# Will this change to a Trainium2 kernel pass its check?

The kernel runs 3 model parts in a row (siglip, confl, internlm) on the 8 cores of one Trainium2 chip. It is written with Tile and Bass and kept as a source tree under src/, which a build step joins into one file. The check builds it, runs it in the instruction-level simulator with the race detector on, and compares the outputs with a reference. The source before the change passes.

## The change

~~~diff
--- a/src/common/plan.py
+++ b/src/common/plan.py
@@ -49,7 +49,7 @@
     yield chain(112096, 128480, ("v2", BF, 128, 32, 128), ("v3", BF, 128, 32, 128))
     yield chain(128480, 175584, ("cw_f1up", BF, 128, 8, 512), ("cw_f1down", BF, 128, 4, 1024), ("cw_qkv", BF, 128, 3, 8, 128), ("cw_o", BF, 128, 1, 1024),
                 ("cw_pw1", BF, 128, 2, 8, 128), ("cw_pw2", BF, 128, 1, 1024), ("cw_f2up", BF, 128, 8, 512), ("cw_f2down", BF, 128, 4, 1024))
-    yield chain(128480, 144864, ("iw_qkv", BF, 128, 16, 512))
+    yield chain(128480, 144864, ("iw_q", BF, 128, 16, 256), ("iw_k", BF, 128, 16, 128), ("iw_v", BF, 128, 16, 128))
     yield chain(144864, 153056, ("iw_o", BF, 128, 16, 256))
     yield chain(175584, SLAB, ("kTc", BF, 128, 128, 128))
     yield chain(191968, 208352, ("rowT", BF, 1, 2048), ("sg_qkv", BF, 128, 3, 9, 144))
--- a/src/confl/plan.py
+++ b/src/confl/plan.py
@@ -36,11 +36,11 @@
 def load_gated(nc, a, s, ins, pid):
     for i in range(2):
         src = rows(ins["confl_w_pw1"], 8)[:, :, bass.ds(pid * 128 + 1024 * i, 128)]
-        nc.scalar.dma_start(out=a["cw_pw1"][:, i, :, :], in_=src).then_inc(s.pw_in, 16)
+        nc.sync.dma_start(out=a["cw_pw1"][:, i, :, :], in_=src).then_inc(s.pw_in, 16)
 def norm_rows(nc, s, ins, rows):
     for i, n in enumerate(NORM):
         for j in range(2):
-            nc.gpsimd.dma_start(out=rows[2 * i + j, :], in_=ins["confl_" + ("g_", "b_")[j] + n]).then_inc(s.row_in, 16)
+            nc.sync.dma_start(out=rows[2 * i + j, :], in_=ins["confl_" + ("g_", "b_")[j] + n]).then_inc(s.row_in, 16)
 def norms(nc, a, s, rows):
     nc.sync.wait_ge(s.row_in, 160)
     for g in range(4):
--- a/src/internlm/plan.py
+++ b/src/internlm/plan.py
@@ -17,12 +17,11 @@
     c, lo = divmod(KB * first, VB)
     n = KB * (end - first)
     stream.load(eng, VAL[first], a[f"v{c}"][:, lo : lo + n, :], src[:, KB * first : KB * end, :])
-def weights(eng, a, stream, ins, which):
-    for i in which:
-        w, lo = ins[f"internlm_w_{'qkv'[i]}"], (0, 256, 384)[i]
+def weights(eng, a, stream, ins):
+    for i, n in enumerate("qkv"):
         for t in range(2):
-            out = a["iw_qkv"][:, 8 * t : 8 * t + 8, lo : lo + w.shape[1]]
-            stream.load(eng, W[2 * i + t], out, w[1024 * t : 1024 * t + 1024, :].rearrange("(p c) n -> p c n", c=8))
+            src = ins[f"internlm_w_{n}"][1024 * t : 1024 * t + 1024, :].rearrange("(p c) n -> p c n", c=8)
+            stream.load(eng, W[2 * i + t], a[f"iw_{n}"][:, 8 * t : 8 * t + 8, :], src)
 def last(eng, a, stream, ins):
     stream.load(eng, WO, a["iw_o"][:, :, :], ins["internlm_w_o"].rearrange("(k p) n -> p k n", p=128))
 
--- a/src/internlm/qkv.py
+++ b/src/internlm/qkv.py
@@ -11,12 +11,13 @@
     for i in range(3):
         v.wait_ge(*stream.at(plan.W[2 * i + t]))
     t and v.drain()
-    for c in range(K):
-        w, g = a["iw_qkv"][:, c, :], gains[:, c : c + 1]
-        if t:
-            x = v.scalar_tensor_tensor(w, a["iw_qkv"][:, K + c, :], g, w, ALU.mult, ALU.add)
-        else:
-            x = v.tensor_scalar(w, w, g, None, ALU.mult)
+    for part in (a["iw_q"], a["iw_k"], a["iw_v"]):
+        for c in range(K):
+            w, g = part[:, c, :], gains[:, c : c + 1]
+            if t:
+                x = v.scalar_tensor_tensor(w, part[:, K + c, :], g, w, ALU.mult, ALU.add)
+            else:
+                x = v.tensor_scalar(w, w, g, None, ALU.mult)
     x.then_inc(s.il_fold, 1)
 def project(nc, a, s, arrived):
     t = nc.tensor
@@ -24,8 +25,9 @@
     t.wait_ge(s.kt_act, 16)
     t.wait_ge(s.gat[1], ARRIVE * arrived)
     for m, (bank, lo) in enumerate(OUT):
+        part, first = ((a["iw_q"], 0), (a["iw_q"], B), (a["iw_k"], 0), (a["iw_v"], 0))[m]
         for c in range(K):
-            w = a["iw_qkv"][:, c, m * B : m * B + B]
+            w = part[:, c, first : first + B]
             x = t.matmul(a.bank[bank][:, lo : lo + B], w, tokens.tile(a["hall1"], c, 1), start=c == 0, stop=c == K - 1)
         m and x.then_inc(s.il_pe, 1)
     nc.scalar.wait_ge(s.il_pe, 4)
--- a/src/prologue.py
+++ b/src/prologue.py
@@ -4,7 +4,7 @@
 from src.internlm import plan as iplan
 from src.siglip import entry, qkv
 from src.siglip import plan as splan
-def first(nc, a, s, stream, ins, vs, vc, vt):
+def first(nc, a, s, stream, ins, vs, vc, vt, rows):
     pid = nc.scalar.partition_id()
     entry.load(nc, a, s, ins, pid)
     splan.vectors(vs, ins)
@@ -19,43 +19,58 @@
     vectors.load(nc.sync, vt, a["rowT"], s.vec_in3)
     vectors.load(nc.sync, vc, a["rowC"], s.vec_in2, slice(-cplan.PIDS))
     vectors.load(nc.scalar, vc, a["rowC"], s.vec_in2, slice(-cplan.PIDS, None))
-    here = nc.sync.partition_id() < 1
+    here = nc.sync.partition_id()
+    cplan.norm_rows(nc, s, ins, rows)
     nc.tensor.wait_ge(s.con_dve, 1)
     ps = a.f32(7, vs.w)
     vectors.columns(nc, a, vs, a["rowS"], ps, (s.vec_in, 16 * splan.FIRST), s.vec_pe, slice(0, 18))
     nc.vector.wait_ge(s.vec_pe, 1)
     nc.vector.tensor_copy(a["biasA"][:, :], ps[:, 0:9])
     nc.vector.tensor_copy(a["gainA"][:, :], ps[:, 9:18]).then_inc(s.col_dve, 1)
-    return pid, here
-def small(nc, a, s, stream, ins, rows):
+    return here
+def small(nc, a, s, stream, ins):
     for eng in (nc.scalar, nc.gpsimd):
         eng.wait_ge(s.gat[1], ARRIVE)
     splan.load_norm(nc, a, s, ins)
-    cplan.norm_rows(nc, s, ins, rows)
     splan.load_rows(nc, a, stream, ins)
     cplan.load_rows(nc, a, stream, ins)
-def bulk(nc, a, s, stream, ins, rows):
+def bulk(nc, a, s, stream, ins, rows, pid):
     wait = lambda sem, n: nc.sync.wait_ge(sem, ARRIVE * n)
     keys = lambda *r: iplan.keys(nc.sync, a, stream, ins, range(*r))
+    values = lambda *r: iplan.values(nc.sync, a, stream, ins, *r)
     wait(s.gat[1], 1)
     splan.load_rest(nc, a, s, stream, ins)
     cplan.load_first(nc, a, stream, ins)
     cplan.norms(nc, a, s, rows)
     nc.sync.wait_ge(s.vec_pe, 4)
     wait(s.gat[1], 2)
-    cplan.load(nc, a, stream, ins, cplan.WQ)
+    values(0, 2)
     wait(s.sct[0][1], 2)
     keys(0, 3)
     cplan.load(nc, a, stream, ins, cplan.WO)
     wait(s.sct[1][1], 2)
+    cplan.load(nc, a, stream, ins, cplan.WQ)
     keys(3, 5)
-    cplan.load(nc, a, stream, ins, cplan.PW2)
     wait(s.sct[0][1], 3)
     keys(5, 6)
+    cplan.load(nc, a, stream, ins, cplan.PW2)
     wait(s.gat[1], 4)
-    iplan.weights(nc.sync, a, stream, ins, range(3))
-    iplan.values(nc.sync, a, stream, ins, 0, 2)
+    cplan.load_gated(nc, a, s, ins, pid)
+    iplan.weights(nc.sync, a, stream, ins)
     keys(6, 7)
+    values(2, 3)
+    values(3, 4)
+    wait(s.gat[1], 5)
+    cplan.load_last(nc.sync, a, stream, ins, cplan.F2UP)
+    keys(7, 8)
+    wait(s.conv, 1)
+    cplan.load_last(nc.sync, a, stream, ins, cplan.F2DOWN)
+    wait(s.sct[1][1], 5)
+    iplan.last(nc.sync, a, stream, ins)
+    wait(s.sct[1][1], 6)
+    values(4, 6)
+    wait(s.gat[1], 7)
+    values(6, 8)
 def columns(nc, a, s, vs, vt, vc):
     ps = a.f32(7, vs.w)
     nc.tensor.wait_ge(s.col_dve, 1)
--- a/src/schedule.py
+++ b/src/schedule.py
@@ -10,7 +10,6 @@
 from src.confl import plan as cplan
 from src.confl import qkv as cqkv
 from src.internlm import keys, mix, scores, spread
-from src.internlm import plan as iplan
 from src.internlm import qkv as iqkv
 from src.siglip import attn as sattn
 from src.siglip import chain as schain
@@ -18,8 +17,7 @@
 from src.siglip import start
 ACT = mybir.ActivationFunctionType
 BF = mybir.dt.bfloat16
-def blocks(nc, a, s, stream, ins, pid, vs, vc, full):
-    act = nc.scalar
+def blocks(nc, a, s, stream, vs, vc, full):
     S, C = (lambda n: a["vecS"][:, vs.col[n] :]), (lambda n: a["vecC"][:, vc.col[n] :])
     C1 = lambda n: C(n)[:, 0:1]
     key = lambda c: keys.chunk(nc, a, s, stream, c, (4, 7))
@@ -72,7 +70,6 @@
     cqkv.project(nc, a, s, stream, 1, 4, C1)
     table(nc, a, ACT.Exp, 2)
     cqkv.rotate(nc, a, s, 1)
-    cplan.load_gated(nc, a, s, ins, pid)
     keep(1, 2)
     outputs.send(nc, s, s.yout0, *((full[0], a[f"y0_{h}"][:, :], h) for h in range(2)))
     attn.run(nc, a, s, stream, 8, 4, (32, 28, 4), 3)
@@ -90,9 +87,6 @@
     warm(nc, a, 5, 2)
     conv.glu(nc, a, s, stream, 0, 5, C1)
     warm(nc, a, 4, 2)
-    act.wait_ge(s.gat[1], ARRIVE * 5)
-    cplan.load_last(act, a, stream, ins, cplan.F2UP)
-    iplan.keys(act, a, stream, ins, (7,))
     conv.glu(nc, a, s, stream, 1, 5, C1)
     table(nc, a, ACT.Silu, 4)
     nc.tensor.wait_ge(s.kt_act, 6)
@@ -103,14 +97,10 @@
     for h in range(2):
         own.seed(nc, a, s, h, 4, 256)
     nc.tensor.wait_ge(s.kt_act, 10)
-    act.wait_ge(s.conv, ARRIVE)
-    cplan.load_last(act, a, stream, ins, cplan.F2DOWN)
     conv.norm(nc, a, s, C1)
     for j, h in enumerate((1, 0)):
         conv.project(nc, a, s, stream, h, (40 + 4 * j, 32 + 2 * j, 8 + 2 * j), {})
     nc.tensor.wait_ge(s.cv_dve, 4)
-    act.wait_ge(s.sct[1][1], ARRIVE * 5)
-    iplan.last(act, a, stream, ins)
     for h in (1, 0):
         got(h, 4, 1.0, True)
         go(h, 4, 3)
@@ -127,9 +117,6 @@
     down2(0, 1, {})
     own.seed(nc, a, s, 1, 5, 256)
     up2(1, 0, {2: lambda: got(1, 5, 0.5, True)})
-    act.wait_ge(s.sct[1][1], ARRIVE * 6)
-    for c in (2, 3):
-        iplan.values(act, a, stream, ins, c, c + 1)
     def last_norm():
         own.average(nc, a, s, 1, 5)
         chain.final(nc, a, s, 1, 5)
@@ -146,9 +133,6 @@
     for send in rest:
         send()
     mix.scatter(nc, a, s)
-    act.wait_ge(s.gat[1], ARRIVE * 7)
-    for c in (4, 6):
-        iplan.values(act, a, stream, ins, c, c + 2)
     warm(nc, a, 20, 0)
 def tail(nc, a, s, full):
     outputs.send(nc, s, s.yout1, (full[2], a["y1_1"][:, :], 0))
@@ -175,11 +159,11 @@
     norms = nc.dram_tensor("norms", [10, 1024], BF)
     done = {(s.fin, 1): [full[0][:, :]], (s.fin1, 1): [full[2][:, :]], (s.fin3, 1): [full[1][:, :]], (s.fin2, 1): a.listed(None, range(8)) + [norms[:, :]]}
     with tc.tile_critical(name="layers", done=done):
-        pid, here = prologue.first(nc, a, s, stream, ins, vs, vc, vt)
+        pid = prologue.first(nc, a, s, stream, ins, vs, vc, vt, norms[:, :])
         start.run(nc, a, s, stream, a["vecS"][:, vs.col["b_q"] :], lambda: prologue.columns(nc, a, s, vs, vt, vc),
-                  lambda: prologue.small(nc, a, s, stream, ins, norms[:, :]))
-        prologue.bulk(nc, a, s, stream, ins, norms[:, :])
-        blocks(nc, a, s, stream, ins, pid, vs, vc, full)
+                  lambda: prologue.small(nc, a, s, stream, ins))
+        prologue.bulk(nc, a, s, stream, ins, norms[:, :], pid)
+        blocks(nc, a, s, stream, vs, vc, full)
         tail(nc, a, s, full)
         nc.gpsimd.wait_ge(s.y_dve, 4)
         outputs.send(nc, s, s.yout2, (full[1], a["y1_0"][:, :], 0))
@@ -196,6 +180,6 @@
         outputs.arrived(nc.gpsimd, s.last, 1)
         nc.gpsimd.nop().then_inc(s.fin2, 1)
     for i in (0, 2, 1):
-        outputs.store(nc.sync, rows[i], full[i], here)
-    nc.sync.dma_start(out=outs[2][:, :], in_=a["y2all"][:, :, :].rearrange("p q w -> p (q w)"), cond=here)
+        outputs.store(nc.sync, rows[i], full[i], pid < 1)
+    nc.sync.dma_start(out=outs[2][:, :], in_=a["y2all"][:, :, :].rearrange("p q w -> p (q w)"), cond=pid < 1)
 
~~~

## Review

The change moves several loads to the sync queue, splits iw_qkv into three tensors and reorders bulk. This opens src/common/plan.py to learn which tensors share bytes with iw_q, iw_k, iw_v and the confl and internlm weights, and how a chain assigns offsets.

~~~text
$ cat -n src/common/plan.py | sed -n '1,80p'
1	from concourse import mybir
2	BF, F = mybir.dt.bfloat16, mybir.dt.float32
3	SLAB = 208896
4	def chain(o, end, *items):
5	    out = {}
6	    for name, dtype, *shape in items:
7	        n = 4 if dtype == F else 2
8	        for s in shape[1:]:
9	            n *= s
10	        out[name] = (o, shape, dtype)
11	        o += -(-n // 32) * 32
12	    assert o <= end, (items[0][0], o, end)
13	    return out
14	def constants():
15	    yield chain(0, 2176, ("ident", BF, 128, 128), ("sel", BF, 128, 2, 32), ("gsum", F, 128, 128), ("selg", BF, 4, 128),
16	                ("perm", BF, 128, 128), ("fold", F, 128, 32), ("ident32", F, 128, 128), ("junk", F, 128, 8), ("ones", F, 128, 1))
17	    yield chain(208352, 208896, ("ones1", F, 1, 128), ("eps", F, 1, 2, 2))
18	    yield chain(2176, 11072, ("biasA", BF, 128, 9), ("gainA", F, 128, 9), ("vecS", F, 128, 64),
19	                ("vecC", F, 128, 64), ("taps", F, 128, 17), ("brow", BF, 4, 8, 288), ("qkvb", F, 128, 6))
20	def owner():
21	    both = lambda name, dtype, n: ((name + "0", dtype, 128, n), (name + "1", dtype, 128, n))
22	    yield chain(11072, 22528, ("xown", F, 128, 2, 288), *both("xn", BF, 288), *both("tmp", F, 288),
23	                *both("hsend", BF, 288), ("st", F, 128, 2, 6), ("mv", F, 128, 2, 2), ("tot", F, 128, 2, 4), ("nw", F, 128, 2, 8),
24	                *both("y0_", BF, 288), *both("y1_", BF, 256), ("y2", BF, 128, 256),
25	                ("selh", BF, 128, 2, 32), ("selgh", BF, 4, 128))
26	def exchange():
27	    both = lambda name, *shape: ((name + "0", BF, *shape), (name + "1", BF, *shape))
28	    yield chain(22528, 55296, *both("hall", 128, 8, 288), *both("part", 128, 2, 1152), *both("recv", 128, 2, 1152), *both("hid", 128, 5, 256))
29	    yield chain(50176, 55296, ("y2all", BF, 128, 8, 256))
30	    yield chain(31744, 40960, ("h1", BF, 128, 9, 512))
31	    yield chain(50176, 55296, ("x64", BF, 64, 1152))
32	def scratch():
33	    yield chain(55296, 67776, ("qT", BF, 128, 2, 512), ("kT", BF, 128, 2, 512), ("V", BF, 128, 4, 144), ("P", BF, 128, 3, 512),
34	                ("PT", BF, 128, 2, 512), ("mixT", BF, 128, 2, 512), ("sm", F, 128, 4, 4))
35	    yield chain(55296, 67776, ("rowS", BF, 1, 5632))
36	    yield chain(67776, 86272, ("cs", BF, 128, 2, 4, 32), ("cexp", BF, 128, 8, 128), ("cosT", BF, 128, 512), ("sinT", BF, 128, 512),
37	                ("swap", BF, 128, 128), ("diag", BF, 128, 15, 128), ("uT", BF, 128, 526), ("qraw", BF, 128, 512), ("kraw", BF, 128, 512),
38	                ("vraw", BF, 128, 2, 256), ("rt", F, 128, 2, 256), ("sig", F, 128, 2, 256), ("cst", F, 128, 4, 6), ("cmv", F, 128, 4, 2),
39	                ("csq", F, 128, 2, 4), ("ctot", F, 128, 2, 4), ("cstall", F, 128, 8, 8), ("cn", BF, 128, 4, 128))
40	    yield chain(68288, 70336, ("inverse", BF, 128, 3, 128))
41	    yield chain(67776, 86272, ("it1", F, 128, 256), ("it2", F, 128, 128), ("rot", F, 128, 128), ("prod", F, 128, 256), ("vT", BF, 128, 128),
42	                ("vN", BF, 128, 128), ("qI", BF, 128, 128, 2), ("sT", F, 128, 256), ("im", F, 128, 4), ("isum", F, 128, 8),
43	                ("iP", F, 128, 2, 128), ("iPb", BF, 128, 2, 128), ("idiag", BF, 128, 2, 128), ("iPT", BF, 128, 128, 2), ("mixI", BF, 128, 2, 128), ("y2o", BF, 128, 256))
44	def weights():
45	    yield chain(86272, 94464, ("normS", BF, 128, 2, 288), ("normL", BF, 128, 10, 256))
46	    yield chain(94880, 128480, ("sw_qkv", BF, 128, 3, 9, 144), ("sw_o", BF, 128, 2, 1152), ("sw_up", BF, 128, 9, 538), ("sw_down", BF, 128, 5, 1152))
47	    yield chain(94464, 102656, ("v0", BF, 128, 32, 128))
48	    yield chain(102656, 110848, ("v1", BF, 128, 32, 128))
49	    yield chain(112096, 128480, ("v2", BF, 128, 32, 128), ("v3", BF, 128, 32, 128))
50	    yield chain(128480, 175584, ("cw_f1up", BF, 128, 8, 512), ("cw_f1down", BF, 128, 4, 1024), ("cw_qkv", BF, 128, 3, 8, 128), ("cw_o", BF, 128, 1, 1024),
51	                ("cw_pw1", BF, 128, 2, 8, 128), ("cw_pw2", BF, 128, 1, 1024), ("cw_f2up", BF, 128, 8, 512), ("cw_f2down", BF, 128, 4, 1024))
52	    yield chain(128480, 144864, ("iw_qkv", BF, 128, 16, 512))
53	    yield chain(144864, 153056, ("iw_o", BF, 128, 16, 256))
54	    yield chain(175584, SLAB, ("kTc", BF, 128, 128, 128))
55	    yield chain(191968, 208352, ("rowT", BF, 1, 2048), ("sg_qkv", BF, 128, 3, 9, 144))
56	    yield chain(175584, 191968, ("rowC", BF, 1, 4096))
57	def tables():
58	    for part in (constants, owner, exchange, scratch, weights):
59	        yield from part()
~~~

Lines 44-56 gave the placement: iw_q, iw_k and iw_v follow one another from 128480 to 144864, iw_o lies at 144864, both over cw_f1up to cw_o; v0 to v3 lie over sw_qkv, sw_o, sw_up and sw_down; kTc lies over rowC, rowT and sg_qkv. Which v tile does each values call fill?

~~~text
$ cat -n src/internlm/plan.py | sed -n '1,60p'
1	KEY = range(40, 48)
2	VAL = {first: 50 + first for first in (0, 2, 3, 4, 6)}
3	W = range(60, 66)
4	WO = 66
5	KB, KQ, VB = 16, 8, 32
6	def vectors(vec, row, ins):
7	    for t in range(2):
8	        vec.add(f"ilm_g{t}", ins["internlm_g_a"][1024 * t : 1024 * t + 1024], 8)
9	    for n in ("cos", "sin"):
10	        row.add(n, ins[f"internlm_{n}"][0, :], starts=(0, 64))
11	def keys(eng, a, stream, ins, chunks):
12	    src = ins["internlm_k_past"].rearrange("(c b) k (q r) e -> c (b k q) (r e)", b=KB, q=KQ)
13	    for c in chunks:
14	        stream.load(eng, KEY[c], a["kTc"][:, KB * c : KB * c + KB, :].rearrange("p b e -> p (b e)"), src[c, :, :])
15	def values(eng, a, stream, ins, first, end):
16	    src = ins["internlm_v_past"].rearrange("b k s e -> s (b k) e")
17	    c, lo = divmod(KB * first, VB)
18	    n = KB * (end - first)
19	    stream.load(eng, VAL[first], a[f"v{c}"][:, lo : lo + n, :], src[:, KB * first : KB * end, :])
20	def weights(eng, a, stream, ins, which):
21	    for i in which:
22	        w, lo = ins[f"internlm_w_{'qkv'[i]}"], (0, 256, 384)[i]
23	        for t in range(2):
24	            out = a["iw_qkv"][:, 8 * t : 8 * t + 8, lo : lo + w.shape[1]]
25	            stream.load(eng, W[2 * i + t], out, w[1024 * t : 1024 * t + 1024, :].rearrange("(p c) n -> p c n", c=8))
26	def last(eng, a, stream, ins):
27	    stream.load(eng, WO, a["iw_o"][:, :, :], ins["internlm_w_o"].rearrange("(k p) n -> p k n", p=128))
~~~

The change moves many loads onto sync in bulk. In src/prologue.py, what is the order of engines and waits before the change in first, small and bulk, and what stands ahead of each moved load?

~~~text
$ cat -n src/prologue.py | sed -n '1,80p'
1	from src.common import consts, exchange, vectors
2	from src.common.exchange import ARRIVE
3	from src.confl import plan as cplan
4	from src.internlm import plan as iplan
5	from src.siglip import entry, qkv
6	from src.siglip import plan as splan
7	def first(nc, a, s, stream, ins, vs, vc, vt):
8	    pid = nc.scalar.partition_id()
9	    entry.load(nc, a, s, ins, pid)
10	    splan.vectors(vs, ins)
11	    vectors.load(nc.sync, vs, a["rowS"], s.vec_in, slice(splan.FIRST))
12	    splan.load(nc, a, stream, ins)
13	    consts.make(nc, a, s)
14	    exchange.prepare(nc, s)
15	    cplan.vectors(vc, vt, ins)
16	    iplan.vectors(vc, vt, ins)
17	    cplan.vectors_pid(vc, ins, pid)
18	    vectors.load(nc.sync, vs, a["rowS"], s.vec_in1, slice(splan.FIRST, None))
19	    vectors.load(nc.sync, vt, a["rowT"], s.vec_in3)
20	    vectors.load(nc.sync, vc, a["rowC"], s.vec_in2, slice(-cplan.PIDS))
21	    vectors.load(nc.scalar, vc, a["rowC"], s.vec_in2, slice(-cplan.PIDS, None))
22	    here = nc.sync.partition_id() < 1
23	    nc.tensor.wait_ge(s.con_dve, 1)
24	    ps = a.f32(7, vs.w)
25	    vectors.columns(nc, a, vs, a["rowS"], ps, (s.vec_in, 16 * splan.FIRST), s.vec_pe, slice(0, 18))
26	    nc.vector.wait_ge(s.vec_pe, 1)
27	    nc.vector.tensor_copy(a["biasA"][:, :], ps[:, 0:9])
28	    nc.vector.tensor_copy(a["gainA"][:, :], ps[:, 9:18]).then_inc(s.col_dve, 1)
29	    return pid, here
30	def small(nc, a, s, stream, ins, rows):
31	    for eng in (nc.scalar, nc.gpsimd):
32	        eng.wait_ge(s.gat[1], ARRIVE)
33	    splan.load_norm(nc, a, s, ins)
34	    cplan.norm_rows(nc, s, ins, rows)
35	    splan.load_rows(nc, a, stream, ins)
36	    cplan.load_rows(nc, a, stream, ins)
37	def bulk(nc, a, s, stream, ins, rows):
38	    wait = lambda sem, n: nc.sync.wait_ge(sem, ARRIVE * n)
39	    keys = lambda *r: iplan.keys(nc.sync, a, stream, ins, range(*r))
40	    wait(s.gat[1], 1)
41	    splan.load_rest(nc, a, s, stream, ins)
42	    cplan.load_first(nc, a, stream, ins)
43	    cplan.norms(nc, a, s, rows)
44	    nc.sync.wait_ge(s.vec_pe, 4)
45	    wait(s.gat[1], 2)
46	    cplan.load(nc, a, stream, ins, cplan.WQ)
47	    wait(s.sct[0][1], 2)
48	    keys(0, 3)
49	    cplan.load(nc, a, stream, ins, cplan.WO)
50	    wait(s.sct[1][1], 2)
51	    keys(3, 5)
52	    cplan.load(nc, a, stream, ins, cplan.PW2)
53	    wait(s.sct[0][1], 3)
54	    keys(5, 6)
55	    wait(s.gat[1], 4)
56	    iplan.weights(nc.sync, a, stream, ins, range(3))
57	    iplan.values(nc.sync, a, stream, ins, 0, 2)
58	    keys(6, 7)
59	def columns(nc, a, s, vs, vt, vc):
60	    ps = a.f32(7, vs.w)
61	    nc.tensor.wait_ge(s.col_dve, 1)
62	    vectors.columns(nc, a, vs, a["rowS"], ps, (s.vec_in1, 16 * (len(vs.loads) - splan.FIRST)), s.vec_pe, slice(18, None))
63	    vectors.keep(nc, ps, a["vecS"][:, 0 : vs.w], (s.vec_pe, 2), s.vec_dve)
64	    for i, (vec, row, sem, out) in enumerate(((vt, "rowT", s.vec_in3, "taps"), (vc, "rowC", s.vec_in2, "vecC"))):
65	        ps = a.f32((2, 4)[i], vec.w)
66	        vectors.columns(nc, a, vec, a[row], ps, (sem, 16 * len(vec.loads)), s.vec_pe)
67	        vectors.keep(nc, ps, a[out][:, 0 : vec.w], (s.vec_pe, 3 + i), s.vec_dve)
68	    for eng in (nc.scalar, nc.vector, nc.tensor):
69	        eng.wait_ge(s.vec_dve, 3)
~~~

In src/schedule.py, where do the scalar loads removed by the change stand relative to the scatters, gathers and products of the layers?

~~~text
$ cat -n src/schedule.py | sed -n '1,80p'
1	from concourse import mybir
2	from src import prologue
3	from src.common import mlp, outputs, own, plan, vectors
4	from src.common.arena import Arena
5	from src.common.exchange import ARRIVE
6	from src.common.sems import Sems
7	from src.common.stream import Stream
8	from src.common.warm import table, warm
9	from src.confl import attn, chain, conv, ff, tables
10	from src.confl import plan as cplan
11	from src.confl import qkv as cqkv
12	from src.internlm import keys, mix, scores, spread
13	from src.internlm import plan as iplan
14	from src.internlm import qkv as iqkv
15	from src.siglip import attn as sattn
16	from src.siglip import chain as schain
17	from src.siglip import ff as sff
18	from src.siglip import start
19	ACT = mybir.ActivationFunctionType
20	BF = mybir.dt.bfloat16
21	def blocks(nc, a, s, stream, ins, pid, vs, vc, full):
22	    act = nc.scalar
23	    S, C = (lambda n: a["vecS"][:, vs.col[n] :]), (lambda n: a["vecC"][:, vc.col[n] :])
24	    C1 = lambda n: C(n)[:, 0:1]
25	    key = lambda c: keys.chunk(nc, a, s, stream, c, (4, 7))
26	    got = lambda h, k, factor, seeded=False: chain.collect(nc, a, s, h, k, factor, seeded)
27	    take = lambda h: chain.handover(nc, a, s, h, 1, 288)
28	    go = lambda h, k, n: chain.settle(nc, a, s, h, k, n)
29	    out = lambda h, k: own.launch(nc, a, s, h, k, 256)
30	    keep = lambda h, k: own.save(nc, a, s, h, k, 256)
31	    sattn.run(nc, a, s, stream)
32	    table(nc, a, ACT.Gelu_apprx_tanh, 0)
33	    warm(nc, a, 5, 4)
34	    schain.settle(nc, a, s, 0)
35	    own.launch(nc, a, s, 0, 0, 288)
36	    schain.collect(nc, a, s, 1)
37	    warm(nc, a, 4, 4)
38	    schain.settle(nc, a, s, 1)
39	    own.launch(nc, a, s, 1, 0, 288)
40	    warm(nc, a, 7, 4)
41	    up_bias = a["vecS"][:, vs.col["b_up"] : vs.col["b_up"] + 4], S("b_up_t")
42	    sff.up(nc, a, s, stream, 0, up_bias, {})
43	    tables.loaded(nc, s, stream)
44	    tables.expand(nc, a, s, stream, a["taps"])
45	    cqkv.clear(nc, a, s)
46	    sff.down(nc, a, s, stream, 0, {})
47	    sff.up(nc, a, s, stream, 1, up_bias, {3: lambda: take(0), 4: lambda: go(0, 1, 0)})
48	    sff.down(nc, a, s, stream, 1, {1: lambda: out(0, 1)})
49	    table(nc, a, ACT.Silu, 1)
50	    tables.turn(nc, a, s)
51	    warm(nc, a, 3, 4)
52	    up1 = lambda h, hooks: ff.up(nc, a, s, stream, h, "f1", 10 + 4 * h, 3, C("b_f1up"), cplan.F1UP, hooks)
53	    down1 = lambda h, hooks: ff.down(nc, a, s, stream, h, "f1", 10 + 4 * h, (24 + 4 * h, 20 + 4 * h, 4), cplan.F1DOWN, hooks)
54	    up1(0, {2: lambda: take(1), 3: lambda: go(1, 1, 0)})
55	    down1(0, {0: lambda: out(1, 1)})
56	    nc.tensor.wait_ge(s.tab_dve, 3)
57	    key(0)
58	    nc.tensor.wait_ge(s.up_act, 14)
59	    up1(1, {2: lambda: got(0, 2, 0.5), 3: lambda: go(0, 2, 1)})
60	    down1(1, {})
61	    nc.gpsimd.wait_ge(s.sct[1][1], ARRIVE * 3)
62	    out(0, 2)
63	    own.seed(nc, a, s, 1, 2, 256)
64	    key(1)
65	    got(1, 2, 0.5, True)
66	    go(1, 2, 1)
67	    nc.tensor.wait_ge(s.kt_act, 4)
68	    cqkv.project(nc, a, s, stream, 0, 4, C1)
69	    out(1, 2)
70	    cqkv.rotate(nc, a, s, 0)
71	    warm(nc, a, 12, 5)
72	    cqkv.project(nc, a, s, stream, 1, 4, C1)
73	    table(nc, a, ACT.Exp, 2)
74	    cqkv.rotate(nc, a, s, 1)
75	    cplan.load_gated(nc, a, s, ins, pid)
76	    keep(1, 2)
77	    outputs.send(nc, s, s.yout0, *((full[0], a[f"y0_{h}"][:, :], h) for h in range(2)))
78	    attn.run(nc, a, s, stream, 8, 4, (32, 28, 4), 3)
79	    table(nc, a, ACT.Sigmoid, 3)
80	    go(0, 3, 2)
~~~

In the remaining lines of src/schedule.py, which steps stand before each removed scalar load?

~~~text
$ cat -n src/schedule.py | sed -n '81,160p'
81	    out(0, 3)
82	    key(2)
83	    keep(0, 3)
84	    got(1, 3, 1.0, True)
85	    go(1, 3, 2)
86	    out(1, 3)
87	    keep(1, 3)
88	    for b in range(4):
89	        mlp.free(nc, s, b)
90	    warm(nc, a, 5, 2)
91	    conv.glu(nc, a, s, stream, 0, 5, C1)
92	    warm(nc, a, 4, 2)
93	    act.wait_ge(s.gat[1], ARRIVE * 5)
94	    cplan.load_last(act, a, stream, ins, cplan.F2UP)
95	    iplan.keys(act, a, stream, ins, (7,))
96	    conv.glu(nc, a, s, stream, 1, 5, C1)
97	    table(nc, a, ACT.Silu, 4)
98	    nc.tensor.wait_ge(s.kt_act, 6)
99	    conv.taps(nc, a, s)
100	    iqkv.angles(nc, a)
101	    for c in (3, 4):
102	        keys.chunk(nc, a, s, stream, c, (2, 3))
103	    for h in range(2):
104	        own.seed(nc, a, s, h, 4, 256)
105	    nc.tensor.wait_ge(s.kt_act, 10)
106	    act.wait_ge(s.conv, ARRIVE)
107	    cplan.load_last(act, a, stream, ins, cplan.F2DOWN)
108	    conv.norm(nc, a, s, C1)
109	    for j, h in enumerate((1, 0)):
110	        conv.project(nc, a, s, stream, h, (40 + 4 * j, 32 + 2 * j, 8 + 2 * j), {})
111	    nc.tensor.wait_ge(s.cv_dve, 4)
112	    act.wait_ge(s.sct[1][1], ARRIVE * 5)
113	    iplan.last(act, a, stream, ins)
114	    for h in (1, 0):
115	        got(h, 4, 1.0, True)
116	        go(h, 4, 3)
117	        out(h, 4)
118	        for c in (5, 6) if h else ():
119	            key(c)
120	        keep(h, 4)
121	    warm(nc, a, 5, 2)
122	    up2 = lambda j, h, hooks: ff.up(nc, a, s, stream, h, "f2", 18 + 4 * j, 6, C("b_f2up"), cplan.F2UP, hooks)
123	    down2 = lambda j, h, hooks, later=None: ff.down(nc, a, s, stream, h, "f2", 18 + 4 * j, (48 + 4 * j, 36 + 4 * j, 12), cplan.F2DOWN, hooks, later)
124	    for t in range(2):
125	        iqkv.fold(nc, a, s, stream, C(f"ilm_g{t}"), t)
126	    up2(0, 1, {})
127	    down2(0, 1, {})
128	    own.seed(nc, a, s, 1, 5, 256)
129	    up2(1, 0, {2: lambda: got(1, 5, 0.5, True)})
130	    act.wait_ge(s.sct[1][1], ARRIVE * 6)
131	    for c in (2, 3):
132	        iplan.values(act, a, stream, ins, c, c + 1)
133	    def last_norm():
134	        own.average(nc, a, s, 1, 5)
135	        chain.final(nc, a, s, 1, 5)
136	        spread.square(nc, a, s)
137	    def last_spread():
138	        spread.average(nc, a, s, 13)
139	        spread.normalize(nc, a, s)
140	    rest = []
141	    down2(1, 0, {0: last_norm, 2: last_spread}, rest)
142	    spread.launch(nc, a, s)
143	    key(7)
144	    mix.residual(nc, a, s)
145	    nc.gpsimd.wait_ge(s.gat[1], ARRIVE * 7)
146	    for send in rest:
147	        send()
148	    mix.scatter(nc, a, s)
149	    act.wait_ge(s.gat[1], ARRIVE * 7)
150	    for c in (4, 6):
151	        iplan.values(act, a, stream, ins, c, c + 2)
152	    warm(nc, a, 20, 0)
153	def tail(nc, a, s, full):
154	    outputs.send(nc, s, s.yout1, (full[2], a["y1_1"][:, :], 0))
155	    table(nc, a, ACT.Exp, 5)
156	    iqkv.project(nc, a, s, 7)
157	    iqkv.rotate(nc, a, s)
158	    scores.cached(nc, a, s, lambda: (own.seed(nc, a, s, 0, 5, 256), own.total(nc, a, s, 0, 5, 256)))
159	    scores.softmax(nc, a, s, lambda: own.add(nc, a, s, 0, 5, 256, 0.5))
160	    own.rows(nc, a, s, 0, own.place(a, 0, 5, 256))
~~~

In src/confl/plan.py, which semaphores do load, load_first, load_last, load_gated, norm_rows and norms raise or wait for, and on which engine?

~~~text
$ cat -n src/confl/plan.py | sed -n '1,70p'
1	from concourse import bass
2	from src.confl.config import TAPS
3	(F1UP, F1DOWN, WQ, WK, WV, WO, COS, SIN, B_F1, B_O, PW2, B_PW2, B_F2, F2UP, F2DOWN) = range(20, 35)
4	PIDS = 2
5	ROW = {"b_f1down": (B_F1, 4), "b_o": (B_O, 5), "b_pw2": (B_PW2, 6), "b_f2down": (B_F2, 7)}
6	NORM = ("f1", "a", "c", "f2", "out")
7	def vectors(vec, row, ins):
8	    g = lambda n: ins[f"confl_{n}"]
9	    for n in ("b_f1up", "b_f2up"):
10	        vec.add(n, g(n), 4)
11	    for n in ("b_q", "b_k", "b_v", "g_dw", "b_dw"):
12	        vec.add(n, g(n))
13	    row.add("taps", g("taps").rearrange("j c -> (j c)"), 1, TAPS)
14	def vectors_pid(vec, ins, pid):
15	    for i, n in enumerate(("b_u", "b_gate")):
16	        vec.add(n, ins["confl_b_pw1"][bass.ds(pid * 128 + 1024 * i, 128)])
17	def rows(w, k):
18	    return w.rearrange("(p c) n -> p c n", c=k)
19	def load_first(nc, a, stream, ins):
20	    for i, n, k in ((F1UP, "f1up", 8), (F1DOWN, "f1down", 4)):
21	        stream.load(nc.sync, i, a[f"cw_{n}"][:, :, :], rows(ins[f"confl_w_{n}"], k))
22	def load(nc, a, stream, ins, which):
23	    g = lambda n: ins[f"confl_{n}"]
24	    put = lambda i, out, in_: stream.load(nc.sync, i, out, in_)
25	    if which == WQ:
26	        for i, n in enumerate("qkv"):
27	            put(WQ + i, a["cw_qkv"][:, i, :, :], rows(g(f"w_{n}"), 8))
28	    else:
29	        name = {WO: "o", PW2: "pw2"}[which]
30	        put(which, a[f"cw_{name}"][:, :, :], rows(g(f"w_{name}"), 1))
31	def load_rows(nc, a, stream, ins):
32	    for n, (i, k) in ROW.items():
33	        stream.load(nc.scalar, i, a["brow"][:, k, 0:256], ins[f"confl_{n}"].rearrange("(g w) -> g w", g=4))
34	    for i, n in enumerate(("cos", "sin")):
35	        stream.load(nc.scalar, COS + i, a["cs"][:, i, :, :], ins[f"confl_{n}"].rearrange("(p t) e -> p t e", t=4))
36	def load_gated(nc, a, s, ins, pid):
37	    for i in range(2):
38	        src = rows(ins["confl_w_pw1"], 8)[:, :, bass.ds(pid * 128 + 1024 * i, 128)]
39	        nc.scalar.dma_start(out=a["cw_pw1"][:, i, :, :], in_=src).then_inc(s.pw_in, 16)
40	def norm_rows(nc, s, ins, rows):
41	    for i, n in enumerate(NORM):
42	        for j in range(2):
43	            nc.gpsimd.dma_start(out=rows[2 * i + j, :], in_=ins["confl_" + ("g_", "b_")[j] + n]).then_inc(s.row_in, 16)
44	def norms(nc, a, s, rows):
45	    nc.sync.wait_ge(s.row_in, 160)
46	    for g in range(4):
47	        src = rows[:, 256 * g : 256 * g + 256].unsqueeze(0).broadcast_to([32, 10, 256])
48	        nc.sync.dma_start(out=a["normL"][32 * g : 32 * g + 32, :, :], in_=src).then_inc(s.norm_in2, 16)
49	def load_last(eng, a, stream, ins, which):
50	    name, k = ("f2up", 8) if which == F2UP else ("f2down", 4)
51	    stream.load(eng, which, a[f"cw_{name}"][:, :, :], rows(ins[f"confl_w_{name}"], k))
~~~

iplan lines 11-27 fix which v tile each load fills and show that all go through stream.load; prologue and schedule lines gave the old order; confl plan lines 36-48 show pw_in, row_in and norm_in2. In src/common/stream.py, how does stream.load choose a semaphore and how does at() turn a load number into a count?

~~~text
$ cat -n src/common/stream.py | sed -n '1,60p'
1	RING = 16
2	class Stream:
3	    def __init__(self, tc):
4	        self.ring, self.place = [tc.alloc_semaphore(f"load{i}") for i in range(RING)], {}
5	    def at(self, key):
6	        i = self.place[key]
7	        return self.ring[i % RING], 16 * (i // RING + 1)
8	    def load(self, eng, key, out, in_):
9	        assert key not in self.place, key
10	        i = self.place[key] = len(self.place)
11	        if i >= RING:
12	            eng.wait_ge(self.ring[i % RING], 16 * (i // RING))
13	        eng.dma_start(out=out, in_=in_).then_inc(self.ring[i % RING], 16)
~~~

stream.load numbers loads in emission order over 16 semaphores and waits for the load 16 earlier. In src/siglip/qkv.py, which engines read or write sw_qkv, the tile under v0, and what do they signal?

~~~text
$ cat -n src/siglip/qkv.py | sed -n '1,70p'
1	from concourse import mybir
2	from src.common import tokens
3	from src.common.exchange import ARRIVE
4	from src.siglip import plan
5	from src.siglip.config import DH, HEADS, K, QKV, SCALE
6	ALU = mybir.AluOpType
7	ACT = mybir.ActivationFunctionType
8	BANKS = (4, 7, 5, 6)
9	def clear(nc, a, s):
10	    for n in ("sw_o", "qT", "kT", "mixT"):
11	        x = nc.gpsimd.memset(a[n][64:128, :, :], 0.0)
12	        n in ("sw_o", "mixT") and x.then_inc(s.zero, 1)
13	FOLD = 3
14	def fold(nc, a, s, stream, part):
15	    t, w, ps, bias = nc.tensor, a["sw_qkv"], a.f32(FOLD, 6), a["biasA"]
16	    t.wait_ge(s.col_dve, 1)
17	    t.wait_ge(*stream.at(plan.WQ + part))
18	    for hd in range(HEADS):
19	        out = ps[0:DH, 2 * part + hd : 2 * part + hd + 1]
20	        for c in range(K):
21	            x = t.matmul(out, w[:, part, c, hd * DH : hd * DH + DH], bias[:, c : c + 1], start=c == 0, stop=c == K - 1, skip_group_check=True)
22	    part == 2 and x.then_inc(s.fold_pe, 1)
23	def scale(nc, a, s, stream, i):
24	    nc.vector.wait_ge(*stream.at(plan.WQ + i))
25	    gain = a["gainA"][:, :].unsqueeze(2).broadcast_to([128, K, QKV])
26	    nc.vector.tensor_tensor(a["sg_qkv"][:, i, :, :], a["sw_qkv"][:, i, :, :], gain, ALU.mult).then_inc(s.fold_w, 1)
27	def scale_k(nc, a, s, stream):
28	    nc.scalar.wait_ge(s.col_dve, 1)
29	    nc.scalar.wait_ge(*stream.at(plan.WK))
30	    for c in range(K):
31	        x = nc.scalar.activation(a["sg_qkv"][:, 1, c, :], a["sw_qkv"][:, 1, c, :], ACT.Copy, scale=a["gainA"][:, c : c + 1])
32	    x.then_inc(s.fold_k, 1)
33	def biases(nc, a, s, cols):
34	    nc.vector.wait_ge(s.fold_pe, 1)
35	    nc.vector.tensor_tensor(a["qkvb"][0:DH, :], a.f32(FOLD, 6)[0:DH, :], cols[0:DH, 0:6], ALU.add).then_inc(s.fold_dve, 1)
36	def keys(nc, a, s, h):
37	    t, hall, w = nc.tensor, a[f"hall{h}"], a["sg_qkv"]
38	    t.wait_ge(s.gat[h], ARRIVE)
39	    for g in range(4):
40	        i, hd = g // 2, g % 2
41	        t.wait_ge(*((s.fold_w, 1), (s.fold_k, 1))[i])
42	        if g == 3 and h == 0:
43	            t.wait_ge(s.own_dve[1], 2)
44	        ps = a.f32(BANKS[g])[0:DH, h * 256 : h * 256 + 256]
45	        for c in range(K):
46	            x = t.matmul(ps, w[:, i, c, hd * DH : hd * DH + DH], tokens.half(hall, c), start=c == 0, stop=c == K - 1, skip_group_check=True)
47	        x.then_inc(s.qk_pe, 1)
48	def keep(nc, a, s):
49	    nc.vector.wait_ge(s.fold_dve, 1)
50	    for eng in (nc.vector, nc.scalar, nc.tensor):
51	        eng.wait_ge(s.zero, 2)
52	    for g in range(4):
53	        i, hd = g // 2, g % 2
54	        ps, b = a.f32(BANKS[g])[0:DH, :], a["qkvb"][0:DH, g : g + 1]
55	        if i:
56	            nc.scalar.wait_ge(s.fold_dve, 1)
57	            nc.scalar.wait_ge(s.qk_pe, 5 + g)
58	            nc.scalar.activation(a["kT"][0:DH, hd, :], ps, ACT.Identity, bias=b).then_inc(s.qk_act, 1)
59	        else:
60	            nc.vector.wait_ge(s.qk_pe, 5 + g)
61	            nc.vector.tensor_scalar(a["qT"][0:DH, hd, :], ps, b, SCALE, ALU.add, ALU.mult).then_inc(s.qk_dve, 1)
62	def order(nc, a, s, h):
63	    eng, sem = ((nc.scalar, s.h1_act), (nc.vector, s.h1_dve))[h]
64	    out = a["h1"][:, :, h * 256 : h * 256 + 256].rearrange("p c (u r i) -> p c u r i", u=2, r=8)
65	    src = a[f"hall{h}"][:, :, :].rearrange("p r (c u i) -> p c u r i", u=2, i=16)
66	    eng.wait_ge(s.gat[h], ARRIVE)
67	    (eng.tensor_copy if h else eng.copy)(out, src).then_inc(sem, 1)
68	def values(nc, a, s):
69	    t, h1, w = nc.tensor, a["h1"], a["sg_qkv"]
70	    t.wait_ge(s.fold_w, 2)
~~~

sw_qkv is read at siglip/qkv.py lines 21, 26, 31, and the removed scalar waits also ordered later scalar work. Hazards: v0 and v1 written earlier, stream ring order, sync blocking, scalar instructions that lose those waits, pid on sync. What do src/common/own.py scalar instructions write and wait for?

~~~text
$ cat -n src/common/own.py | sed -n '1,80p'
1	from concourse import mybir
2	from src.common import exchange
3	from src.common.exchange import ARRIVE
4	from src.common.rsqrt import rsqrt1
5	ALU = mybir.AluOpType
6	BANK = 5
7	BIAS = (0, 1, 4, 5, 6, 7)
8	DIRECT = ((3, 4), (2, 3, 4, 5))
9	HALVED = (2, 5)
10	def place(a, h, k, W):
11	    return a.f32(BANK + h, W) if k in DIRECT[h] else a["xown"][:, h, 0:W]
12	def ones(a, h, k):
13	    return (a["selh"], a["selgh"]) if k in DIRECT[h] and k in HALVED else (a["sel"], a["selg"])
14	def stat(a, h):
15	    return a.bank[BANK + h][:, 500:502]
16	def epsilon(nc, a, h, k, first):
17	    return nc.tensor.matmul(stat(a, h), a["ones1"][:, :], a["eps"][:, int(k > 0), :], start=first, stop=False, skip_group_check=True)
18	def seed(nc, a, s, h, k, W):
19	    t, ps, direct = nc.tensor, a.f32(BANK + h, W), k in DIRECT[h]
20	    t.wait_ge(s.own_dve[h], 2 * k + 2)
21	    t.wait_ge(s.own_act[h], sum(j < k for j in DIRECT[h]))
22	    if direct:
23	        t.matmul(ps, a["ident32"][:, :], a["xown"][:, h, 0:W], start=True, stop=False, skip_group_check=True)
24	    epsilon(nc, a, h, k, not direct)
25	    t.matmul(ps, ones(a, h, k)[1][:, :], a["brow"][:, BIAS[k], 0:W], start=False, stop=False, skip_group_check=True)
26	def total(nc, a, s, h, k, W):
27	    t, ps, recv, sel = nc.tensor, a.f32(BANK + h, W), a[f"recv{h}"], ones(a, h, k)[0]
28	    for u in range(2):
29	        t.wait_ge(s.sct[h][u], ARRIVE * (k + 1))
30	        for g in range(4):
31	            i = t.matmul(ps[32 * g : 32 * g + 32, :], sel[:, u, :], recv[:, u, g * W : g * W + W], start=False, stop=u == 1, skip_group_check=True)
32	    i.then_inc(s.own_pe[h], 1)
33	def add(nc, a, s, h, k, W, factor):
34	    v, x = nc.vector, a["xown"][:, h, 0:W]
35	    v.drain()
36	    v.wait_ge(s.own_pe[h], 2 * k + 2)
37	    if k not in DIRECT[h]:
38	        v.scalar_tensor_tensor(x, a.f32(BANK + h, W), factor, x, ALU.mult, ALU.add)
39	        v.drain()
40	def update(nc, a, s, h, k, W, factor=1.0):
41	    add(nc, a, s, h, k, W, factor)
42	    rows(nc, a, s, h, place(a, h, k, W))
43	def rows(nc, a, s, h, x):
44	    v, st, mv = nc.vector, a["st"][:, h, :], a["mv"][:, h, :]
45	    v.bn_stats(st, x)
46	    v.drain()
47	    v.bn_aggr(mv, st)
48	    v.drain()
49	    v.scalar_tensor_tensor(mv[:, 1:2], mv[:, 0:1], mv[:, 0:1], mv[:, 1:2], ALU.mult, ALU.add).then_inc(s.own_dve[h], 1)
50	def average(nc, a, s, h, k):
51	    nc.tensor.wait_ge(s.own_dve[h], 2 * k + 3)
52	    nc.tensor.matmul(stat(a, h), a["gsum"][:, :], a["mv"][:, h, :], start=False, stop=True, skip_group_check=True).then_inc(s.own_pe[h], 1)
53	def moments(nc, a, s, h, k):
54	    v, ps, tot = nc.vector, stat(a, h), a["tot"][:, h, :]
55	    v.wait_ge(s.own_pe[h], 2 * k + 3)
56	    v.tensor_scalar(tot[:, 2:3], ps[:, 0:1], ps[:, 0:1], ps[:, 1:2], ALU.mult, ALU.subtract)
57	    return ps[:, 0:1], rsqrt1(v, tot[:, 2:3], a["nw"][:, h, :])
58	def normalize(nc, a, s, h, k, W, gain, bias):
59	    v, xn, tmp = nc.vector, a[f"xn{h}"][:, 0:W], a[f"tmp{h}"][:, 0:W]
60	    mean, r = moments(nc, a, s, h, k)
61	    v.scalar_tensor_tensor(tmp, place(a, h, k, W), mean, gain, ALU.subtract, ALU.mult)
62	    v.drain()
63	    v.scalar_tensor_tensor(xn, tmp, r, bias, ALU.mult, ALU.add)
64	    turn(nc, a, s, h, W)
65	def turn(nc, a, s, h, W):
66	    v, xn, K = nc.vector, a[f"xn{h}"][:, 0:W], W // 32
67	    v.drain()
68	    v.transpose(a[f"hsend{h}"][:, 0:W].rearrange("p (c t) -> p c t", c=K), xn.rearrange("p (q c) -> p c q", c=K)).then_inc(s.own_dve[h], 1)
69	def save(nc, a, s, h, k, W):
70	    nc.scalar.wait_ge(s.own_dve[h], 2 * k + 4)
71	    nc.scalar.copy(a["xown"][:, h, 0:W], place(a, h, k, W)).then_inc(s.own_act[h], 1)
72	def launch(nc, a, s, h, k, W, hold=True):
73	    nc.gpsimd.wait_ge(s.own_dve[h], 2 * k + 4)
74	    exchange.gather(nc, s, a[f"hall{h}"][:, :, 0:W], a[f"hsend{h}"][:, 0:W], s.gat[h])
75	    if hold:
76	        nc.gpsimd.wait_ge(s.gat[h], ARRIVE * (k + 2))
~~~

In src/confl/conv.py, which scalar instructions follow the removed waits on gat[1] and conv, and which waits of their own do they have?

~~~text
$ cat -n src/confl/conv.py | sed -n '1,70p'
1	from concourse import mybir
2	from src.common import exchange, mlp, tokens
3	from src.common.exchange import ARRIVE
4	from src.common.rsqrt import rsqrt
5	from src.confl import plan
6	from src.confl.config import D, EPS, K, TAPS
7	ALU = mybir.AluOpType
8	ACT = mybir.ActivationFunctionType
9	AX = mybir.AxisListType
10	GLU = ((0, 1), (2, 3))
11	CV = (4, 7, 0, 1)
12	def glu(nc, a, s, stream, h, arrived, vec):
13	    t, hall, w = nc.tensor, a[f"hall{h}"], a["cw_pw1"]
14	    t.wait_ge(s.gat[h], ARRIVE * arrived)
15	    t.wait_ge(s.pw_in, 32)
16	    for i in (1, 0):
17	        for c in range(K):
18	            x = t.matmul(a.f32(GLU[h][i], 256), w[:, i, c, :], tokens.half(hall, c), start=c == 0, stop=c == K - 1)
19	        x.then_inc(s.glu_pe, 1)
20	    nc.scalar.wait_ge(s.glu_pe, 2 * h + 1)
21	    nc.scalar.activation(a["sig"][:, h, :], a.f32(GLU[h][1], 256), ACT.Sigmoid, bias=vec("b_gate")).then_inc(s.glu_act, 1)
22	    nc.vector.wait_ge(s.glu_act, h + 1)
23	    nc.vector.wait_ge(s.glu_pe, 2 * h + 2)
24	    nc.vector.scalar_tensor_tensor(a["uT"][:, 7 + 256 * h : 263 + 256 * h], a.f32(GLU[h][0], 256), vec("b_u"), a["sig"][:, h, :], ALU.add, ALU.mult).then_inc(s.glu_dve, 1)
25	def taps(nc, a, s):
26	    p, v = nc.tensor, nc.vector
27	    for t in range(4):
28	        p.wait_ge(s.glu_dve, 2 if t else 1)
29	        for j in range(TAPS):
30	            x = p.matmul(a.f32(CV[t], 128), a["uT"][:, t * 128 + j : t * 128 + j + 128], a["diag"][:, j, :], start=j == 0, stop=j == TAPS - 1)
31	        x.then_inc(s.cv_pe, 1)
32	        v.wait_ge(s.cv_pe, t + 1)
33	        v.bn_stats(a["cst"][:, t, :], a.f32(CV[t], 128))
34	        v.drain()
35	        v.bn_aggr(a["cmv"][:, t, :], a["cst"][:, t, :])
36	    mv, sq = a["cmv"], a["csq"][:, 0, :]
37	    v.drain()
38	    v.tensor_tensor(sq, mv[:, :, 0], mv[:, :, 0], ALU.mult)
39	    v.drain()
40	    v.tensor_tensor(mv[:, :, 1], mv[:, :, 1], sq, ALU.add).then_inc(s.cst_dve, 1)
41	    nc.gpsimd.wait_ge(s.cst_dve, 1)
42	    exchange.gather(nc, s, a["cstall"][:, :, :], mv[:, :, :].rearrange("p t z -> p (t z)"), s.conv)
43	def norm(nc, a, s, vec):
44	    v, tot, sq = nc.vector, a["ctot"], a["csq"][:, 0, :]
45	    v.wait_ge(s.conv, ARRIVE)
46	    v.tensor_reduce(tot[:, :, :], a["cstall"][:, :, :].rearrange("p r (t z) -> p z t r", z=2), AX.X, ALU.add)
47	    v.drain()
48	    v.tensor_scalar(tot[:, :, :], tot[:, :, :], 0.125, None, ALU.mult)
49	    v.drain()
50	    v.tensor_tensor(sq, tot[:, 0, :], tot[:, 0, :], ALU.mult)
51	    v.drain()
52	    v.scalar_tensor_tensor(tot[:, 1, :], sq, EPS, tot[:, 1, :], ALU.subtract, ALU.subtract)
53	    rs = rsqrt(v, tot[:, 1, :], a["csq"])
54	    v.drain()
55	    for n, t in enumerate((2, 3, 0, 1)):
56	        h = t // 2
57	        v.tensor_scalar(a["cn"][:, t, :], a.f32(CV[t], 128), tot[:, 0, t : t + 1], rs[:, t : t + 1], ALU.subtract, ALU.mult).then_inc(s.cv_dve, 1)
58	        nc.tensor.wait_ge(s.cv_dve, n + 1)
59	        nc.tensor.transpose(a.b16(2 + h, 256)[:, (t % 2) * 128 : (t % 2) * 128 + 128], a["cn"][:, t, :], a["ident"][:, :]).then_inc(s.cv_tr, 1)
60	        if t % 2:
61	            nc.scalar.wait_ge(s.cv_tr, n + 1)
62	            nc.scalar.activation(a["mixT"][:, 0, h * 256 : h * 256 + 256], a.b16(2 + h, 256), ACT.Silu, bias=vec("b_dw"), scale=vec("g_dw")).then_inc(s.cv_act, 1)
63	def project(nc, a, s, stream, h, pieces, hooks):
64	    lhs = lambda m, u: a["mixT"][:, 0, h * 256 + u * 128 : h * 256 + u * 128 + 128]
65	    mlp.down(mlp.steps(nc, a, s, h, pieces, D, lhs, [128], a["cw_pw2"], [(s.cv_act, 2 - h)], stream.at(plan.PW2), (1, 3), banks=CV), hooks)
~~~

In src/common/mlp.py, how do the scalar instructions that write part and hid tiles wait for earlier sends and reads of these tiles?

~~~text
$ cat -n src/common/mlp.py | sed -n '1,80p'
1	from concourse import mybir
2	from src.common import exchange, tokens
3	from src.common.exchange import ARRIVE
4	ACT = mybir.ActivationFunctionType
5	def up(nc, a, s, h, n, K, w, sizes, func, bias, arrived, loaded, hooks):
6	    t, hall, hid = nc.tensor, a[f"hall{h}"], a[f"hid{h}"]
7	    t.wait_ge(s.gat[h], ARRIVE * arrived)
8	    t.wait_ge(*loaded)
9	    for m, rows in enumerate(sizes):
10	        ps = a.f32((n + m) % 2, 256)
11	        free(nc, s, (n + m) % 2)
12	        if n + m > 1:
13	            t.wait_ge(s.up_act, n + m - 1)
14	        for c in range(K):
15	            i = t.matmul(ps[0:rows, :], w(c, m), tokens.half(hall, c), start=c == 0, stop=c == K - 1)
16	        i.then_inc(s.up_pe, 1)
17	        nc.scalar.wait_ge(s.up_pe, n + m + 1)
18	        nc.scalar.activation(hid[0:rows, m, :], ps[0:rows, :], func, bias=bias(m)[0:rows, 0:1]).then_inc(s.up_act, 1)
19	        hooks.get(m, lambda: None)()
20	def pieces(D):
21	    return [(u, lo, min(512, D - lo)) for u in range(2) for lo in range(0, D, 512)]
22	def free(nc, s, bank):
23	    if bank in s.pieces:
24	        nc.tensor.wait_ge(*s.pieces.pop(bank))
25	def steps(nc, a, s, h, n, D, lhs, sizes, w, ready, loaded, dve=(), later=None, banks=(2, 3)):
26	    t, part, count = nc.tensor, a[f"part{h}"], len(pieces(D)) // 2
27	    def copied(q):
28	        mine = sum(p in dve for p in range(q))
29	        return n[1] + q - mine, n[2] + mine
30	    def step(q, u, lo, cols):
31	        if q == 0:
32	            t.wait_ge(*loaded)
33	        bank = banks[(n[0] + q) % len(banks)]
34	        free(nc, s, bank)
35	        ps, on_dve = a.f32(bank, cols), q in dve
36	        s.pieces[bank] = (s.dn_dve, copied(q + 1)[1]) if on_dve else (s.dn_act, copied(q + 1)[0])
37	        for m, rows in enumerate(sizes):
38	            if q == 0 or (u == 1 and lo == 0):
39	                t.wait_ge(*ready[m] if q == 0 else ready[-1])
40	            i = t.matmul(ps, lhs(m, u), w[0:rows, m, lo : lo + cols], start=m == 0, stop=m == len(sizes) - 1)
41	        i.then_inc(s.dn_pe, 1)
42	        eng = nc.vector if on_dve else nc.scalar
43	        eng.wait_ge(s.dn_pe, n[0] + q + 1)
44	        out = part[:, u, lo : lo + cols]
45	        (eng.tensor_copy(out, ps) if on_dve else eng.copy(out, ps)).then_inc(s.dn_dve if on_dve else s.dn_act, 1)
46	        if q % count == count - 1:
47	            send = lambda: scatter(nc, a, s, h, u, D, copied(q + 1))
48	            send() if later is None else later.append(send)
49	    return [lambda q=q, p=p: step(q, *p) for q, p in enumerate(pieces(D))]
50	def down(todo, hooks):
51	    for q, step in enumerate(todo):
52	        step()
53	        hooks.get(q, lambda: None)()
54	def scatter(nc, a, s, h, u, D, copies):
55	    nc.gpsimd.wait_ge(s.dn_act, copies[0])
56	    nc.gpsimd.wait_ge(s.dn_dve, copies[1])
57	    exchange.scatter(nc, s, a[f"recv{h}"][:, u : u + 1, 0:D], a[f"part{h}"][:, u : u + 1, 0:D], s.sct[h][u])
~~~

The scalar lines printed from own.py, conv.py and mlp.py wait for counts from PE or own_dve, and the refills of part that follow mlp.up or conv.glu stand behind the gat waits at mlp.py line 7 or conv.py line 14. In src/internlm/scores.py, do the scalar instructions behind the removed gat[1] wait of 7 have their own waits on PE or vector counts?

~~~text
$ cat -n src/internlm/scores.py | sed -n '1,65p'
1	from concourse import mybir
2	from src.internlm.config import B, SCALE
3	ALU = mybir.AluOpType
4	ACT = mybir.ActivationFunctionType
5	AX = mybir.AxisListType
6	LATE = 96
7	def cached(nc, a, s, hook):
8	    t, ps = nc.tensor, a.f32(2, 256)
9	    out = ps.rearrange("p (g b) -> p b g", g=2)
10	    t.wait_ge(s.il_dve, 2)
11	    for b in range(B):
12	        if b == LATE:
13	            t.wait_ge(s.il_dve, 3)
14	            for g in range(2):
15	                x = t.matmul(fresh(a)[:, g : g + 1], a["prod"][:, g * B : g * B + B], a["ones"][:, 0:1], start=True, stop=True, skip_group_check=True)
16	            x.then_inc(s.il_pe, 1)
17	        x = t.matmul(out[:, b, :], a["kTc"][:, b, :], a["qI"][:, b, :], start=b == 0, stop=b == B - 1, skip_group_check=True)
18	    x.then_inc(s.il_pe, 1)
19	    nc.scalar.wait_ge(s.il_pe, 6)
20	    nc.scalar.copy(a["sT"][:, :], ps).then_inc(s.il_act, 1)
21	    t.wait_ge(s.il_act, 1)
22	    t.transpose(a.b16(6, B), a["vT"][:, :], a["ident"][:, :]).then_inc(s.il_pe, 1)
23	    nc.scalar.wait_ge(s.il_pe, 7)
24	    nc.scalar.copy(a["vN"][:, :], a.b16(6, B)).then_inc(s.il_act, 1)
25	    t.wait_ge(s.il_act, 2)
26	    for g in range(2):
27	        x = t.transpose(a.f32(3, 256)[:, g * 128 : g * 128 + 128], a["sT"][:, g * 128 : g * 128 + 128], a["ident32"][:, :])
28	    x.then_inc(s.il_pe, 1)
29	    hook()
30	def fresh(a):
31	    return a.bank[1][:, 256:258]
32	def softmax(nc, a, s, gap):
33	    v, sc = a.f32(3, 256).rearrange("p (g s) -> p g s", g=2), nc.scalar
34	    d, m, sn, t = nc.vector, a["im"], fresh(a), a["isum"]
35	    d.wait_ge(s.il_pe, 8)
36	    d.tensor_reduce(m[:, 0:2], v, AX.X, ALU.max)
37	    d.drain()
38	    d.tensor_tensor(m[:, 0:2], m[:, 0:2], sn, ALU.max)
39	    d.drain()
40	    d.tensor_scalar(m[:, 2:4], m[:, 0:2], -SCALE, None, ALU.mult).then_inc(s.il_dve, 1)
41	    sc.wait_ge(s.il_dve, 4)
42	    for g in range(2):
43	        sc.activation(a["iP"][:, g, :], v[:, g, :], ACT.Exp, bias=m[:, 2 + g : 3 + g], scale=SCALE, accum_out=t[:, g : g + 1])
44	        x = sc.activation(t[:, 2 + g : 3 + g], sn[:, g : g + 1], ACT.Exp, bias=m[:, 2 + g : 3 + g], scale=SCALE)
45	    x.then_inc(s.il_act, 1)
46	    gap()
47	    d.wait_ge(s.il_act, 4)
48	    d.tensor_tensor(t[:, 4:6], t[:, 0:2], t[:, 2:4], ALU.add)
49	    d.drain()
50	    d.reciprocal(t[:, 6:8], t[:, 4:6])
51	    d.drain()
52	    for g in range(2):
53	        x = d.tensor_scalar(a["iPb"][:, g, :], a["iP"][:, g, :], t[:, 6 + g : 7 + g], None, ALU.mult)
54	    x.then_inc(s.il_dve, 1)
55	    for g in range(2):
56	        d.tensor_scalar(a["idiag"][:, g, :], a["ident"][:, :], t[:, 2 + g : 3 + g], t[:, 6 + g : 7 + g], ALU.mult, ALU.mult)
57	    nc.tensor.wait_ge(s.il_dve, 5)
58	    pt = a.b16(4, 256)
59	    for g in range(2):
60	        x = nc.tensor.transpose(pt[:, g * 128 : g * 128 + 128], a["iPb"][:, g, :], a["ident"][:, :])
61	    x.then_inc(s.il_pe, 1)
62	    d.wait_ge(s.il_pe, 9)
63	    d.tensor_copy(a["iPT"][:, :, :], pt.rearrange("p (g b) -> p b g", g=2)).then_inc(s.il_dve, 1)
~~~

scores.py lines 19, 23 and 41 keep their own waits.

## Verdict

1. The change splits iw_qkv, loads v0 and v1 earlier, and moves scalar and gpsimd loads onto sync. iw_q, iw_k, iw_v keep 128480 to 144864 (8192 + 4096 + 4096 bytes).
2. v0 ends at 102656, where sw_qkv ends (94880 + 7776). Of its readers, siglip/qkv.py 21 is on PE itself, and 26 and 31 signal PE through fold_w and fold_k; attention, own.py 29 and 73-74 precede gat[1] of 2. Closed.
3. v1 lies over sw_o and sw_up. gat[1] of 4 follows launch(1, 2), schedule.py 69, after the siglip layer. The new weights lie over f1 tiles, finished by line 60. Closed.
4. Stream (stream.py 8-13) waits for the load 16 earlier; those stand in first, in small or earlier on sync, so no cycle.
5. Blocking on sync weighs most. WQ precedes gat 4, PW2 and pw1 precede gat 5 and conv, the W loads and F2 precede sct[1][1] of 6, key 7 precedes gat 7. Each wait's producers need only loads placed ahead. No deadlock.
6. Scalar loses its waits, but mlp.py 17 and 43, conv.py 61, own.py 70, scores.py 19, 23, 41 wait themselves; refills of part follow gat waits on PE (mlp.py 7, conv.py 14). Closed.
7. Open: the lowering of pid on sync. Likely harmless, since the old code already used such values.

Forecast: passes.

## The check

~~~text
tile_stack_siglip_confl_internlm.py: 41 modules, 1541 lines
Relative error of output 0 in the simulator: 3.650e-03
Relative error of output 1 in the simulator: 4.978e-03
Relative error of output 2 in the simulator: 6.420e-03
1 passed
~~~

## What the pass rests on

The run passed with relative errors of 3.650e-03, 4.978e-03 and 6.420e-03. The choice tested now is the wait for gat[1] of 2 that stands before values(0, 2) in bulk. Without it, does the run report the write of v0 against the reads of sw_qkv at siglip/qkv.py lines 26 and 31?

In bulk, the sync wait for gat[1] of 2 keeps the load of v0 (94464 to 102656) behind the readers of sw_qkv (94880 to 102656), since the own core's second gather follows siglip attention. Without it, sync has passed gat[1] of 1 and vec_pe of 4. scale reads sw_qkv on the vector engine, and scale_k reads part 1 on scalar; neither signals those two counts in the lines shown. The write of v0 should then be unordered with these reads, a data race.

~~~diff
--- a/src/prologue.py
+++ b/src/prologue.py
@@ -43,7 +43,6 @@
     cplan.load_first(nc, a, stream, ins)
     cplan.norms(nc, a, s, rows)
     nc.sync.wait_ge(s.vec_pe, 4)
-    wait(s.gat[1], 2)
     values(0, 2)
     wait(s.sct[0][1], 2)
     keys(0, 3)
~~~

Data race: the race detector likely raises RaceCondition between the sync DMA into v0 and a read of sw_qkv by the vector instruction at src/siglip/qkv.py line 26 or the scalar one at line 31.

~~~text
tile_stack_siglip_confl_internlm.py: 41 modules, 1540 lines
E   concourse.bass_interp.WorkerRaceCondition: Worker process crashed during simulation: 1 (exit code 1), 2 (exit code 1), 3 (exit code 1), 4 (exit code 1), 5 (exit code 1), 6 (exit code 1), 7 (exit code 1), 8 (exit code 1)
E   Worker 1 raised bass_rust.RaceCondition: Single-core race (core 0)
E   WRITE(timed_kernel/v0_190) without proper synchronization with prior op READ(timed_kernel/sw_qkv_186) which is DVE instruction #43, but this WRITE is only synchronized with DVE instructions through #42. The current op is SDMA packets on HWDGE queue of SP (qSPDynamicHW) engines 0,1,2,3,4,5,6,7,8,9,10,11,12,13,14,15 (#39 on engine 0).
E   Prior Instruction I-441 : DVE TensorTensor wait:S[load0]>=16 out=[dt.bfloat16@timed_kernel/sg_qkv_208_set:[[3888, 128], [1, 1296]]] in=[dt.bfloat16@timed_kernel/sw_qkv_186_set:[[3888, 128], [1, 1296]], dt.float32@timed_kernel/gainA_106_set:[[9, 128], [1, 9], [0, 144]]] op=AluOpType.mult  update:S[fold_w]++1 layer=timed_kernel
E   Current Instruction I-707 :  SP DMACopy wait:S[load1]>=16 out=[dt.bfloat16@timed_kernel/v0_190_set:[[4096, 128], [128, 32], [1, 128]]] in=[dt.bfloat16@internlm_v_past_set:[[512, 32], [16384, 32], [1, 512]]] queue=qSPDynamicHW mode=Copy oob_is_err=True cce_op=AluOpType.bypass single_packet=False dst_dge_shape=(262144, 4, 256, 32, 1048576, 32, 0, 1) ant_dge_precooked=False  update:S[load1]+=16 layer=timed_kernel
E   Prior READ AP: PhysicalAccessPattern(ap=[[3888, 128], [1, 1296]], offset=0, dtype=dt.bfloat16, dynamic_ap_info=None, memref='timed_kernel/sw_qkv_186', memsetref='timed_kernel/sw_qkv_186_set', shape_register=None, bass_ap=None)
E   Current WRITE AP: PhysicalAccessPattern(ap=[[16384, 32], [128, 32], [4096, 4], [1, 128]], offset=0, dtype=dt.bfloat16, dynamic_ap_info=None, memref='timed_kernel/v0_190', memsetref='timed_kernel/v0_190_set', shape_register=None, bass_ap=None)
E   Shadow view of prior READ:22
E   Shadow view of current WRITE:718
E   Prior Instruction Traceback:
E     File "test_sim_stack_siglip_confl_internlm.py", line 1161, in test_tile_stack_siglip_confl_internlm
E       _rtest()
E     File "test_sim_stack_siglip_confl_internlm.py", line 867, in test_tile_stack_siglip_confl_internlm
E       _ret = tile_stack_siglip_confl_internlm_kernel(tc, ins, outs)
E     File "src/main.py:6, in tile_stack_siglip_confl_internlm_kernel
E       schedule__run(tc, ins, outs)
E     File "src/schedule.py:163, in schedule__run
E       siglip_start__run(nc, a, s, stream, a["vecS"][:, vs.col["b_q"] :], lambda: prologue__columns(nc, a, s, vs, vt, vc),
E     File "src/siglip/start.py:16, in siglip_start__run
E       siglip_qkv__scale(nc, a, s, stream, 0)
E     File "src/siglip/qkv.py:26, in siglip_qkv__scale
E       nc.vector.tensor_tensor(a["sg_qkv"][:, i, :, :], a["sw_qkv"][:, i, :, :], gain, siglip_qkv__ALU.mult).then_inc(s.fold_w, 1)
E   Current Instruction Traceback:
E     File "test_sim_stack_siglip_confl_internlm.py", line 1161, in test_tile_stack_siglip_confl_internlm
E       _rtest()
E     File "test_sim_stack_siglip_confl_internlm.py", line 867, in test_tile_stack_siglip_confl_internlm
E       _ret = tile_stack_siglip_confl_internlm_kernel(tc, ins, outs)
E     File "src/main.py:6, in tile_stack_siglip_confl_internlm_kernel
E       schedule__run(tc, ins, outs)
E     File "src/schedule.py:165, in schedule__run
E       prologue__bulk(nc, a, s, stream, ins, norms[:, :], pid)
E     File "src/prologue.py:46, in prologue__bulk
E       values(0, 2)
E     File "src/prologue.py:40, in <lambda>
E       values = lambda *r: internlm_plan__values(nc.sync, a, stream, ins, *r)
E     File "src/internlm/plan.py:19, in internlm_plan__values
E       stream.load(eng, internlm_plan__VAL[first], a[f"v{c}"][:, lo : lo + n, :], src[:, internlm_plan__KB * first : internlm_plan__KB * end, :])
E     File "src/common/stream.py:13, in load
E       eng.dma_start(out=out, in_=in_).then_inc(self.ring[i % common_stream__RING], 16)
E   caused by RuntimeError: in instruction I-707: OpDebugInfo(OpDebugInfoData { op_name: None, tensorizer_id: None, filename: Some("tile_stack_siglip_confl_internlm.py"), lineno: Some(72), bass_funcname: Some("common_stream__Stream.load"), kernel_name: Some("test_tile_stack_siglip_confl_internlm:timed_kernel"), 
E   (The other workers' errors are in this exception's `raised`, and on stderr.)
1 failed
~~~

## Why

In src/common/plan.py, v0 overlaps sw_qkv, and in bulk the changed kernel loads v0 after sync waits for gat[1] of 2, where the source waited for 4. The vector reads of sw_qkv at siglip/qkv.py line 26 raise fold_w, for which PE waits at lines 41 and 70; own.launch(1, 0), the second gather on gat[1], stands after siglip attention in schedule.py. The changed kernel passed. With that wait alone removed, worker 1 raised RaceCondition: the v0 write was synchronized with DVE only through #42, and the sw_qkv read is #43. The runs do not isolate the other moved loads, the iw_qkv split or the dropped scalar waits.

The v0 load over sw_qkv held behind gat[1] of 4 in the source and of 2 in the changed kernel, and failed with no gat[1] wait beyond 1 ahead of it.

Read before the verdict: src/common/plan.py:1-80, src/internlm/plan.py:1-60, src/prologue.py:1-80, src/schedule.py:1-80, src/schedule.py:81-160, src/confl/plan.py:1-70, src/common/stream.py:1-60, src/siglip/qkv.py:1-70, src/common/own.py:1-80, src/confl/conv.py:1-70, src/common/mlp.py:1-80, src/internlm/scores.py:1-65.
